# Will this change to a Trainium2 kernel pass its check?

The kernel runs 3 model parts in a row (pythia, phi, minicpm) on the 8 cores of one Trainium2 chip. It is written with Tile and Bass and kept as a source tree under src/, which a build step joins into one file. The check builds it, runs it in the instruction-level simulator with the race detector on, and compares the outputs with a reference. The source before the change passes.

## The change

~~~diff
--- a/src/common/exchange.py
+++ b/src/common/exchange.py
@@ -3,6 +3,7 @@
 from src.common.base import BF16, CORES, D, ENG, GROUPS, P
 from src.common.order import free_of
 from src.common.routes import arms
+STEPS = (1, 3, 13, 14, 15)
 class Flow:
     def __init__(self, slot):
         self.slot = slot
@@ -44,6 +45,13 @@
     def gather(self, flow, there, here, word, **sizes):
         self._broadcast(flow, there, here, repeat=word, sizes=sizes)
     def arrive(self, flow, *buffers):
+        self.nn = getattr(self, 'nn', 0) + 1
+        print('ARRIVE', self.nn, flow.broadcast, [b.tensor.name for b in buffers])
+        if self.nn in STEPS and flow.broadcast == 16:
+            for _ in range(7):
+                self.cc.wait_inc(flow.slot, 2, block_collective=True)
+            self.cc.wait_inc(flow.slot, 2, acquire=list(buffers), block_collective=True)
+            return
         self.cc.wait_inc(flow.slot, flow.broadcast, acquire=list(buffers))
     def reader(self, inst):
         return free_of(self.tc, inst, self.triggers, "the arrivals cover the data")
~~~

## Review

The change splits the wait of selected arrivals in src/common/exchange.py into seven waits of 2 without acquire and one wait of 2 with acquire. What do the slot, the broadcast count and the trigger side in that file look like?

~~~text
$ cat -n src/common/exchange.py | sed -n '1,80p'
1	from contextlib import contextmanager
2	from concourse import bass
3	from src.common.base import BF16, CORES, D, ENG, GROUPS, P
4	from src.common.order import free_of
5	from src.common.routes import arms
6	class Flow:
7	    def __init__(self, slot):
8	        self.slot = slot
9	        self.broadcast = 0
10	        self.pieces = 0
11	class Exchange:
12	    def __init__(self, tc, arena):
13	        self.tc, self.nc, self.arena, self.cc, self.ranks, self.triggers = tc, tc.nc, arena, None, {}, []
14	    def open(self, shared, flows, counted=1, own_barrier=False):
15	        self.collective = self.tc.collective(
16	            replica_groups=GROUPS, shared_outs=shared, sems=flows + counted, alternate_barrier_sems=own_barrier
17	        )
18	        self.cc = self.collective.__enter__()
19	        self.slots = list(self.cc.sems)
20	        self.spare = [self.slots.pop() for _ in range(counted)]
21	        self.sent = self.spare.pop() if counted else None
22	        self.triggers, self.sources, self.told, self.counted = [], [], 0, 0
23	    def close(self):
24	        assert not self.slots, "flows of the block that nothing uses"
25	        for view in self.sources:
26	            self.arena.check_view(view)
27	        self.collective.__exit__(None, None, None)
28	    @contextmanager
29	    def block(self, shared, flows, **kind):
30	        self.open(shared, flows, **kind)
31	        yield self
32	        self.close()
33	    def flow(self):
34	        return Flow(self.slots.pop(0))
35	    def _broadcast(self, flow, there, here, **word):
36	        flow.broadcast += self.cc.remote_dma_broadcast_einops(
37	            there, here, remote_sem=flow.slot, local_sem=self.sent, **word
38	        )
39	        self.triggers.append(self.cc.last_trigger)
40	        self.sources.append(here)
41	        self.counted += 1
42	    def scatter(self, flow, there, here, word, **sizes):
43	        self._broadcast(flow, there, here, rearrange=word, sizes=sizes)
44	    def gather(self, flow, there, here, word, **sizes):
45	        self._broadcast(flow, there, here, repeat=word, sizes=sizes)
46	    def arrive(self, flow, *buffers):
47	        self.cc.wait_inc(flow.slot, flow.broadcast, acquire=list(buffers))
48	    def reader(self, inst):
49	        return free_of(self.tc, inst, self.triggers, "the arrivals cover the data")
50	    def _send(self, flow, there, here, arm, target):
51	        self.cc.remote_dma(
52	            there, here, remote_sem=flow.slot, local_sem=self.sent, pid=arm.chip[target].pnc,
53	            routing_id=arm.chip[target].rid, dma_engine_mask=arm.mask(arm.rank, target),
54	        )
55	    def swap(self, flow, there, here, shared):
56	        for arm in arms(self.tc, ENG.Pool):
57	            other = arm.rank ^ 1
58	            self._send(flow, there(arm.rank), here(arm.rank), arm, other)
59	            self.cc.wait_inc(flow.slot, arm.engines(other, arm.rank), acquire=[shared])
60	    def to_root(self, sends, arrived=(), last=False):
61	        self.sources += [here for _, pieces in sends for _, here in pieces(0)]
62	        for arm in arms(self.tc, ENG.Pool):
63	            for flow, pieces in sends if arm.rank else ():
64	                for there, here in pieces(arm.rank):
65	                    self._send(flow, there, here, arm, 0)
66	            if arm.rank == 0:
67	                for flow, buffers in arrived:
68	                    pieces = flow.pieces + sum(len(to(0)) for of, to in sends if of is flow)
69	                    self.cc.wait_inc(flow.slot, pieces * arm.arrivals(), acquire=buffers)
70	            if last:
71	                told = self.told + sum(len(to(0)) for _, to in sends)
72	                self._settle(told * arm.engines(arm.rank, 0) if arm.rank else 0)
73	        for flow, pieces in sends:
74	            flow.pieces += len(pieces(0))
75	            self.told += len(pieces(0))
76	    def all_to_root(self, flow, pieces, masks, arrived):
77	        self.sources += [here for _, here in pieces(0)]
78	        union = 0
79	        for mask in masks:
80	            union |= mask
~~~

Line 47 holds one wait_inc on flow.slot with flow.broadcast and acquire of the buffers; lines 35 to 41 add the broadcast counts. The hazards are counts met by partial increments and readers ordered by only the last wait. Where is wait_inc defined and what mentions block_collective?

~~~text
$ grep -rnE 'block_collective|def wait_inc|def remote_dma_broadcast' lib/concourse
(library or docs, not printed)
~~~

Line 47 of src/common/exchange.py passes no block_collective to wait_inc, while the change does. Which lines of src/ call arrive, scatter, gather, flow or block?

~~~text
$ grep -rnE '\.arrive\(|\.scatter\(|\.gather\(|\.flow\(\)|\.block\(|Exchange\(|exchange\.open|\.swap\(|wait_inc' src
src/pythia/down.py:63:    scatter(k, k.xch.flow(), received(k, i), k.part[i % 2])
src/pythia/down.py:74:    rows, flow = k.rows_of[i], k.xch.flow()
src/pythia/attention.py:53:    with k.xch.block([k.mixR[:]], 1, counted=0, own_barrier=True) as xch:
src/pythia/attention.py:55:        xch.swap(xch.flow(), there, here, k.mixR[:])
src/common/partials.py:5:    k.xch.scatter(flow, recv[tokens], flat(partial)[tokens], "R p S n -> S p R n")
src/common/partials.py:6:    k.xch.arrive(flow, recv[tokens])
src/common/layer.py:10:        self.stream, self.xch, self.hands = Stream(tc), Exchange(tc, arena), Handshake(tc)
src/common/exchange.py:47:        self.cc.wait_inc(flow.slot, flow.broadcast, acquire=list(buffers))
src/common/exchange.py:59:            self.cc.wait_inc(flow.slot, arm.engines(other, arm.rank), acquire=[shared])
src/common/exchange.py:69:                    self.cc.wait_inc(flow.slot, pieces * arm.arrivals(), acquire=buffers)
src/common/exchange.py:92:                self.cc.wait_inc(flow.slot, CORES * sum(mask.bit_count() for mask in masks), acquire=[arrived])
src/common/exchange.py:97:        self.cc.wait_inc(self.sent, count, acquire_for_writing=self.sources)
src/common/exchange.py:101:        self.cc.wait_inc(self.sent, count, acquire_for_writing=self.sources, block_collective=True)
src/common/exchange.py:109:    flow = k.xch.flow()
src/common/exchange.py:110:    k.xch.scatter(flow, there, here, word, **sizes)
src/common/exchange.py:111:    k.xch.arrive(flow, there)
src/common/exchange.py:113:    flow = k.xch.flow()
src/common/exchange.py:115:        k.xch.gather(flow, there, here, word)
src/common/exchange.py:116:    k.xch.arrive(flow, whole)
src/common/exchange.py:118:    k.xch.gather(flow, x.rearrange("p (r f) -> p r f", r=CORES), mine, "R p f -> S p R f")
src/common/exchange.py:119:    k.xch.arrive(flow, x)
src/phi/down.py:20:    scatter(k, k.xch.flow(), k.recv[:], k.partial[tt], tokens)
src/phi/out.py:16:    k.root = [k.xch.flow() for _ in range(TT)]
src/phi/out.py:20:    hand_on(k, k.xch.flow(), k.heir.x[:], xs)
src/minicpm/ffn.py:77:    k.xch.all_to_root(k.xch.flow(), pieces, OUT_ENGINES, k.orow[:])
~~~

The grep pointed to wait_inc at line 727 of lib/concourse/tile.py and to the description of slots at lines 607 to 716; in src/ the arrive callers are partials.py line 6 and exchange.py lines 111, 116 and 119. How does wait_inc treat several waits on one slot, and does each consume its count?

~~~text
$ cat -n lib/concourse/tile.py | sed -n '727,806p'
(library or docs, not printed)
~~~

The grep in lib/ also pointed to lines 607 to 716 of lib/concourse/tile.py, which speak of block_collective and the token of a wait. Which rules do these lines set for waits that execute, for slots and for order among waits?

~~~text
$ cat -n lib/concourse/tile.py | sed -n '585,664p'
(library or docs, not printed)
~~~

The src/ grep named lines 92 to 119 of src/common/exchange.py as further waits and callers of arrive. What do settle, scatter, hand_on and the gathers there do around each arrival, and in what order?

~~~text
$ cat -n src/common/exchange.py | sed -n '76,125p'
76	    def all_to_root(self, flow, pieces, masks, arrived):
77	        self.sources += [here for _, here in pieces(0)]
78	        union = 0
79	        for mask in masks:
80	            union |= mask
81	        for arm in arms(self.tc, ENG.Pool):
82	            root = arm.chip[0]
83	            transfers = [
84	                bass.RemoteDMATransfer(
85	                    dma_engine_mask=mask, srcs=[bass.Src(here)],
86	                    dsts=[bass.Dst(there, rid=root.rid, pnc=root.pnc, write_sem=flow.slot.sem)],
87	                )
88	                for mask, (there, here) in zip(masks, pieces(arm.rank))
89	            ]
90	            self.cc.remote_dma_fused(transfers, local_sem=self.sent)
91	            if arm.rank == 0:
92	                self.cc.wait_inc(flow.slot, CORES * sum(mask.bit_count() for mask in masks), acquire=[arrived])
93	            self._settle((self.told * arm.engines(arm.rank, 0) if arm.rank else 0) + union.bit_count())
94	    def settle_broadcasts(self):
95	        assert not self.told
96	        count = self.counted * self.nc.gpsimd.remote_dma_broadcast_local_sem_inc
97	        self.cc.wait_inc(self.sent, count, acquire_for_writing=self.sources)
98	        self.sent, self.sources, self.counted = self.spare.pop(), [], 0
99	    def _settle(self, told):
100	        count = self.counted * self.nc.gpsimd.remote_dma_broadcast_local_sem_inc + told
101	        self.cc.wait_inc(self.sent, count, acquire_for_writing=self.sources, block_collective=True)
102	    def rank(self, queue):
103	        if queue not in self.ranks:
104	            self.ranks[queue] = queue.partition_id()
105	        return self.ranks[queue]
106	    def store(self, queue, out, here):
107	        queue.dma_start(out=out, in_=here, cond=self.rank(queue) == 0)
108	def all_to_all(k, there, here, word, **sizes):
109	    flow = k.xch.flow()
110	    k.xch.scatter(flow, there, here, word, **sizes)
111	    k.xch.arrive(flow, there)
112	def all_gather(k, whole, parts, word):
113	    flow = k.xch.flow()
114	    for there, here in parts:
115	        k.xch.gather(flow, there, here, word)
116	    k.xch.arrive(flow, whole)
117	def hand_on(k, flow, x, mine):
118	    k.xch.gather(flow, x.rearrange("p (r f) -> p r f", r=CORES), mine, "R p f -> S p R f")
119	    k.xch.arrive(flow, x)
120	class Rows:
121	    def __init__(self, whole):
122	        self.whole = whole
123	        self.slots = whole.rearrange("p (r f) -> p r f", r=CORES)
124	    def store(self, xch, queue, out):
125	        xch.store(queue, out, self.whole)
~~~

The lines of lib/concourse/tile.py showed that a wait with block_collective executes as a Pool wait until the slot reaches the count, and that the group deadlocks if a later send of that collective is part of the awaited set, or if a peer must have such a send before making its own counted one. Open hazards: Pool order against peers' sends, partial counts met by different increments, and acquires on the last wait. Which lines of lib/ speak of such a wait in the race detector?

~~~text
$ grep -rnE '[Ss]emaphore race|sem_race|SemaphoreRace|different increments|partial (wait|count)|ambiguous' lib/concourse
(library or docs, not printed)
~~~

The order of the arrivals in the build depends on the joined program, which the lines so far did not show. In what order does src/main.py run the layers?

~~~text
$ cat -n src/main.py | sed -n '1,80p'
1	from src.common.program import run, shards_of
2	from src.minicpm.layer import MiniCPM
3	from src.phi.layer import Phi
4	from src.pythia.layer import Pythia
5	LAYERS = (Pythia, Phi, MiniCPM)
6	TIMELINE = (
7	    "pythia.head",
8	    "pythia.two",
9	    "pythia.up",
10	    "pythia.rest phi.fetch",
11	    "phi.hand pythia.down",
12	    "phi.stats0 pythia.second",
13	    "pythia.third phi.turn0 phi.stats1",
14	    "phi.totals pythia.fifth",
15	    "phi.turn1 phi.qkv0 pythia.sixth minicpm.meet",
16	    "phi.qkv1",
17	    "phi.up phi.up_more pythia.end",
18	    "minicpm.hand minicpm.fetch phi.down0",
19	    "minicpm.more minicpm.ready phi.out0 minicpm.squares phi.down1",
20	    "minicpm.gate minicpm.start minicpm.rms phi.sum0 minicpm.project phi.root0 minicpm.main",
21	    "pythia.store_last minicpm.keys minicpm.position",
22	    "minicpm.att0 phi.send",
23	    "phi.store0 minicpm.att1",
24	    "minicpm.att2",
25	    "minicpm.values phi.end minicpm.mix phi.store1",
26	    "minicpm.ffn phi.closed",
27	)
28	def input_shard_spec():
29	    return shards_of(LAYERS)
30	def tile_stack_pythia_phi_minicpm_b_kernel(tc, ins, outs):
31	    run(tc, LAYERS, TIMELINE, ins, outs)
~~~

Line 42 of the stub lib/concourse/race_detector.pyi declares the class SemaphoreRace and gives no rule for it; src/main.py shows Pythia, then Phi, then MiniCPM stages interleaved in TIMELINE. Which exchange calls does Pythia's down section make, in order, and how does each interleave with arrivals?

~~~text
$ cat -n src/pythia/down.py | sed -n '40,112p'
40	    with k.tc.tile_critical(name="down_last", done=done):
41	        steps = [(k.mixT[:, j, tokens], k.wo[j][:]) for j in range(2)]
42	        steps += [(k.hid[f][:, tokens], DOWN.of(k.wdn, f)) for f in range(NF)]
43	        free = {0: k.wo[0], 1: k.wo[1]} | {b + 1: k.wdn[n] for n, (_, b) in enumerate(DOWN.cuts)}
44	        for n, (features, weights) in enumerate(steps[:-1]):
45	            *_, last = products(features, weights, start=n == 0)
46	            if n in free:
47	                last.then_inc(hands.full, 1)
48	                full += 1
49	                done[hands.full, full] = [free[n]]
50	        for rank in pe_arms(k.nc):
51	            if owns_rest(rank, i):
52	                products(k.mixR[:, tokens], k.wo[2][:])
53	        for inst in products(*steps[-1], stop=True):
54	            inst.then_inc(hands.full, 1)
55	        for n, (acc, c) in enumerate(chunks):
56	            k.act.wait_ge(hands.full, full + n + 1)
57	            k.copy("a", part[:, :, c, :], acc[:]).then_inc(hands.free, 1)
58	        done[hands.full, full + len(chunks)] = [k.wo[2], k.wdn[len(DOWN) - 1], k.mixT, k.mixR, *k.hid]
59	        done[hands.free, len(chunks)] = [*(acc for acc, _ in chunks), part]
60	def received(k, i):
61	    return k.recv[i % 2][:]
62	def send(k, i, settle=True):
63	    scatter(k, k.xch.flow(), received(k, i), k.part[i % 2])
64	    if i >= HANDED:
65	        hold(k.tc, k.xch.triggers[-1].ins, k.heir.seen[i % 2], "the buffer is free everywhere")
66	    if settle:
67	        k.xch.settle_broadcasts()
68	def mine(k, i):
69	    return k.mine[i][:] if i < HANDED else k.rows_of[i].mine
70	def sum_tile(k, i):
71	    add_up = split_sum if i < HANDED else pair_sum
72	    add_up(k, mine(k, i), received(k, i), k.two[:], k.xcols[:, i], k.bias[:])
73	def leave(k, i, **last):
74	    rows, flow = k.rows_of[i], k.xch.flow()
75	    if i < HANDED:
76	        hand_on(k, flow, rows.whole, mine(k, i))
77	        store(k, i)
78	    else:
79	        rows.keep(k.pool)
80	        k.xch.to_root([(flow, rows.pieces(0, OWN))], [(flow, [rows.whole])], **last)
81	def store(k, i):
82	    k.rows_of[i].store(k.xch, k.sp, k.out[i * P : (i + 1) * P, :])
83	def down(k):
84	    project(k, 0)
85	    k.rows_of = [*(Rows(x[:]) for x in k.heir.x), *(GatheredRows(k, k.own, n) for n in range(NT - HANDED))]
86	    shared = [recv[:] for recv in k.recv] + [rows.whole for rows in k.rows_of]
87	    k.xch.open(shared, 2 * NT, counted=NT, own_barrier=True)
88	    bias_sum(k, k.bias[:], k.bias16[:])
89	    send(k, 0)
90	    sum_tile(k, 0)
91	    leave(k, 0)
92	    send(k, 1)
93	def second(k):
94	    sum_tile(k, 1)
95	    leave(k, 1)
96	def third(k):
97	    project(k, 1)
98	    send(k, 2)
99	def fifth(k):
100	    project_last(k)
101	    send(k, 3, settle=False)
102	def sixth(k):
103	    sum_tile(k, 2)
104	    leave(k, 2)
105	def end(k):
106	    sum_tile(k, 3)
107	    leave(k, 3, last=True)
108	    k.xch.close()
109	    store(k, 2)
110	def store_last(k):
111	    store(k, 3)
~~~

Lines 62 to 111 of src/pythia/down.py showed that line 63 sends tile i, and lines 76 and 80 hand it on or send it to the root. The grep in lib/ pointed to lines 655 to 726 of lib/concourse/tile.py for waits on a slot that Pool executes. Which rules do they give for sends and further waits on one slot?

~~~text
$ cat -n lib/concourse/tile.py | sed -n '665,726p'
(library or docs, not printed)
~~~

Line 952 of lib/concourse/tile.py, found by the first grep there, defines the broadcast whose result src/common/exchange.py line 36 adds up. Which count does it return?

~~~text
$ cat -n lib/concourse/tile.py | sed -n '952,1031p'
(library or docs, not printed)
~~~

Line 1009 of lib/concourse/tile.py returns the trigger's remote_sem_inc; those lines do not show that it is 16. The lines read do not show how the detector treats a wait short of the full count. Does the check report a semaphore race at the first split arrival?

## Verdict

1. The change replaces the marker at src/common/exchange.py line 47 by eight waits of 2 on flow.slot that execute on Pool (lib/concourse/tile.py lines 746 to 749), for arrivals 1, 3, 13, 14 and 15 whose broadcast count is 16.
2. By TIMELINE, arrivals 1 and 3 are the scatters of send(0) and send(1) in src/pythia/down.py.
3. Acquire: the buffers hang on the eighth wait, whose total of 8 times 2 is the old 16. The token keeps it behind the seven others, so readers likely still follow all the data.
4. Deadlock: each arrive follows its own sends, as partials.py lines 5 and 6, exchange.py lines 110 and 111, and 115 and 116 show. tile.py lines 770 to 773 name two ways to a deadlock: a later send of this collective is part of the awaited set, or a peer must have such a send before making its own counted one. None of the first kind was seen in the lines read. Peers' dependence on later Pool work was not fully read, so this remains open, but unlikely.
5. Counts: before, a reader waited for the whole set. Now Pool also waits for 2, 4, up to 14, while the broadcasts of eight cores raise the same slot with nothing ordering them. Any sender's increments can meet these values.
6. The detector's rule lies in Rust and was not shown, so this point is weighed as open. It weighs most: a semaphore race is likely reported at the first split wait.

Forecast: semaphore race.

## The check

~~~text
tile_stack_pythia_phi_minicpm_b.py: 48 modules, 2657 lines
E   concourse.bass_interp.WorkerRaceCondition: Worker process crashed during simulation: 4 (exit code 1), 5 (exit code 1), 6 (exit code 1)
E   Worker 4 raised bass_rust.SemaphoreRace: Pool (I-3913) waits for semaphore $116 collective_1_88 >= 2, which can be met by core 7 (I-3908) (incremented it to 2) and also by core 3 (I-3908) (incremented it to 8): on hardware the wait may pass after either.
E   (The other workers' errors are in this exception's `raised`, and on stderr.)
1 failed
~~~

## Finding the cause

The check answered with a SemaphoreRace: Pool's I-3913 waits for collective_1_88 >= 2, which core 7 raised to 2 and core 3 to 8. Which lines of check.log belong to that?

~~~text
$ grep -rnE 'ARRIVE|collective_1_|I-39[01]|SemaphoreRace' check.log
45:bass_rust.SemaphoreRace: Pool (I-3913) waits for semaphore $116 collective_1_88 >= 2, which can be met by core 7 (I-3908) (incremented it to 2) and also by core 4 (I-3908) (incremented it to 8): on hardware the wait may pass after either.
59:bass_rust.SemaphoreRace: Pool (I-3913) waits for semaphore $116 collective_1_88 >= 2, which can be met by core 7 (I-3908) (incremented it to 2) and also by core 5 (I-3908) (incremented it to 6): on hardware the wait may pass after either.
73:bass_rust.SemaphoreRace: Pool (I-3913) waits for semaphore $116 collective_1_88 >= 2, which can be met by core 7 (I-3908) (incremented it to 2) and also by core 3 (I-3908) (incremented it to 8): on hardware the wait may pass after either.
88:E   Worker 4 raised bass_rust.SemaphoreRace: Pool (I-3913) waits for semaphore $116 collective_1_88 >= 2, which can be met by core 7 (I-3908) (incremented it to 2) and also by core 3 (I-3908) (incremented it to 8): on hardware the wait may pass after either.
~~~

The printed message leaves open how the split wait now stands in the changed file. What exactly are the lines of arrive and of STEPS in src/common/exchange.py?

~~~text
$ cat -n src/common/exchange.py | sed -n '1,58p'
1	from contextlib import contextmanager
2	from concourse import bass
3	from src.common.base import BF16, CORES, D, ENG, GROUPS, P
4	from src.common.order import free_of
5	from src.common.routes import arms
6	STEPS = (1, 3, 13, 14, 15)
7	class Flow:
8	    def __init__(self, slot):
9	        self.slot = slot
10	        self.broadcast = 0
11	        self.pieces = 0
12	class Exchange:
13	    def __init__(self, tc, arena):
14	        self.tc, self.nc, self.arena, self.cc, self.ranks, self.triggers = tc, tc.nc, arena, None, {}, []
15	    def open(self, shared, flows, counted=1, own_barrier=False):
16	        self.collective = self.tc.collective(
17	            replica_groups=GROUPS, shared_outs=shared, sems=flows + counted, alternate_barrier_sems=own_barrier
18	        )
19	        self.cc = self.collective.__enter__()
20	        self.slots = list(self.cc.sems)
21	        self.spare = [self.slots.pop() for _ in range(counted)]
22	        self.sent = self.spare.pop() if counted else None
23	        self.triggers, self.sources, self.told, self.counted = [], [], 0, 0
24	    def close(self):
25	        assert not self.slots, "flows of the block that nothing uses"
26	        for view in self.sources:
27	            self.arena.check_view(view)
28	        self.collective.__exit__(None, None, None)
29	    @contextmanager
30	    def block(self, shared, flows, **kind):
31	        self.open(shared, flows, **kind)
32	        yield self
33	        self.close()
34	    def flow(self):
35	        return Flow(self.slots.pop(0))
36	    def _broadcast(self, flow, there, here, **word):
37	        flow.broadcast += self.cc.remote_dma_broadcast_einops(
38	            there, here, remote_sem=flow.slot, local_sem=self.sent, **word
39	        )
40	        self.triggers.append(self.cc.last_trigger)
41	        self.sources.append(here)
42	        self.counted += 1
43	    def scatter(self, flow, there, here, word, **sizes):
44	        self._broadcast(flow, there, here, rearrange=word, sizes=sizes)
45	    def gather(self, flow, there, here, word, **sizes):
46	        self._broadcast(flow, there, here, repeat=word, sizes=sizes)
47	    def arrive(self, flow, *buffers):
48	        self.nn = getattr(self, 'nn', 0) + 1
49	        print('ARRIVE', self.nn, flow.broadcast, [b.tensor.name for b in buffers])
50	        if self.nn in STEPS and flow.broadcast == 16:
51	            for _ in range(7):
52	                self.cc.wait_inc(flow.slot, 2, block_collective=True)
53	            self.cc.wait_inc(flow.slot, 2, acquire=list(buffers), block_collective=True)
54	            return
55	        self.cc.wait_inc(flow.slot, flow.broadcast, acquire=list(buffers))
56	    def reader(self, inst):
57	        return free_of(self.tc, inst, self.triggers, "the arrivals cover the data")
58	    def _send(self, flow, there, here, arm, target):
~~~

arrive in the changed file splits the arrivals numbered in STEPS with a count of 16. A single executing wait must still suit the helpers that drop dependencies. What do free_of and hold in src/common/order.py require?

~~~text
$ cat -n src/common/order.py | sed -n '1,60p'
1	from concourse import mybir
2	def hold(tc, inst, after, reason):
3	    sync = mybir.DependencyInfo(mybir.DependencyClass.Sync, mybir.DependencyReason.DATA)
4	    tc.add_manual_dep(inst, after.ins.name, sync, reason=reason)
5	def free_of(tc, inst, others, reason):
6	    for other in others:
7	        tc.declare_no_dep(inst.ins, other.ins, reason=reason)
8	    return inst
~~~

Lines 45 to 88 of check.log name cores 3, 4, 5 and 7 as senders of I-3908 into the slot. Which source lines of src/ do the tracebacks print with the failing wait, and so which arrival is it?

~~~text
$ cat -n check.log | sed -n '1,60p'
1	INFO:   [cond-exclusive-waw] 8 predicated DRAM writes, 0 Sync edges downgraded to NoSync
2	INFO:   [tile-sched] seeded slot tags at schedule_block entry: 273
3	INFO: coresim phase load the stock activation tables: 0.19s wall, 0.19s cpu in this process
4	INFO: coresim shared blob: 0.08GiB/core x 8 cores = 0.61GiB (poisoned at alloc) less 0.23GiB of inputs used in place; top mems: pythia_w_up=0.01GiB, pythia_w_down=0.01GiB, phi_w_up=0.01GiB, phi_w_down=0.01GiB, minicpm_lat_past=0.00GiB, minicpm_w_up=0.00GiB, minicpm_w_gate=0.00GiB, minicpm_w_down=0.00GiB; the run needs 0.4GiB (extra 0.0GiB), 0.4GiB fits
5	INFO: coresim phase allocate and poison shared mems (84 mems): 0.36s wall, 2.11s cpu in this process
6	INFO: forking 8 workers one after another
22	Worker: 1, cores: [0]
23	Worker: 2, cores: [1]
24	Worker: 3, cores: [2]
25	Worker: 4, cores: [3]
26	Worker: 5, cores: [4]
27	Worker: 6, cores: [5]
28	Worker: 7, cores: [6]
29	Worker: 8, cores: [7]
30	INFO: coresim phase fork 8 workers: 0.19s wall, 0.17s cpu in this process
31	INFO: coresim phase copy 0.3 GB of inputs into 8 cores (0.2 GB used in place): 0.05s wall, 0.12s cpu in this process
32	Worker 5 failed:
45	bass_rust.SemaphoreRace: Pool (I-3913) waits for semaphore $116 collective_1_88 >= 2, which can be met by core 7 (I-3908) (incremented it to 2) and also by core 4 (I-3908) (incremented it to 8): on hardware the wait may pass after either.
46	Worker 6 failed:
59	bass_rust.SemaphoreRace: Pool (I-3913) waits for semaphore $116 collective_1_88 >= 2, which can be met by core 7 (I-3908) (incremented it to 2) and also by core 5 (I-3908) (incremented it to 6): on hardware the wait may pass after either.
60	Worker 4 failed:
~~~

The log's tracebacks print no line of src/, so the arrival stays unnamed; order.py lines 5 to 8 only declare missing dependencies. The message and lines 50 to 53 of src/common/exchange.py agree on the threshold of 2. Does one executing wait for the whole count remove the race and keep the block on Pool?

The message names Pool's I-3913, which waits for collective_1_88 >= 2. Core 7's I-3908 raised the slot to 2, and core 3's, in the report of worker 4, to 8. Lines 51 to 53 of src/common/exchange.py, which the change added, split an arrival of 16 into eight executing waits of 2. The first threshold is 2, but peers broadcast into the same slot with nothing ordering them, so any sender can meet it; likely the later partial thresholds have the same fault. The marker in the old line 47 asked for flow.broadcast, the whole set. One executing wait for that whole count can be met by the complete set alone and still holds Pool as the change intended.

~~~diff
--- a/src/common/exchange.py
+++ b/src/common/exchange.py
@@ -48,9 +48,7 @@
         self.nn = getattr(self, 'nn', 0) + 1
         print('ARRIVE', self.nn, flow.broadcast, [b.tensor.name for b in buffers])
         if self.nn in STEPS and flow.broadcast == 16:
-            for _ in range(7):
-                self.cc.wait_inc(flow.slot, 2, block_collective=True)
-            self.cc.wait_inc(flow.slot, 2, acquire=list(buffers), block_collective=True)
+            self.cc.wait_inc(flow.slot, flow.broadcast, acquire=list(buffers), block_collective=True)
             return
         self.cc.wait_inc(flow.slot, flow.broadcast, acquire=list(buffers))
     def reader(self, inst):
~~~

The check likely passes: each of the five executing waits asks for all 16 increments of its slot, so no partial threshold is left. A deadlock through Pool's order or another order fault is less likely.

~~~text
tile_stack_pythia_phi_minicpm_b.py: 48 modules, 2655 lines
Relative error of output 0 in the simulator: 3.905e-03
Relative error of output 1 in the simulator: 5.740e-03
Relative error of output 2 in the simulator: 7.356e-03
1 passed
~~~

## Why

In src/common/exchange.py the change split the wait in arrive, for arrivals numbered in STEPS with a count of 16, into eight executing waits of 2 on one slot. The run stopped with SemaphoreRace: Pool's I-3913 waits for collective_1_88 >= 2, which by all three reports can be met by core 7's I-3908 and also by the I-3908 of core 3, 4 or 5. With one executing wait for flow.broadcast in place of the eight, the check passed. The reports name the threshold 2 alone, so the runs do not show whether the later thresholds would race too.

In these runs, arrive held where each wait asked for the whole flow.broadcast, executing or not, and failed where the count of 16 was split into executing waits of 2.

Read before the verdict: src/common/exchange.py:1-80, lib/concourse/tile.py:727-806, lib/concourse/tile.py:585-664, src/common/exchange.py:76-125, src/main.py:1-80, src/pythia/down.py:40-112, lib/concourse/tile.py:665-726, lib/concourse/tile.py:952-1031.
